# Will this change to a Trainium2 kernel pass its check?

The kernel runs 3 model parts in a row (unet, mamba780, pythia1b) on the 8 cores of one Trainium2 chip. It is written with Tile and Bass and kept as a source tree under src/, which a build step joins into one file. The check builds it, runs it in the instruction-level simulator with the race detector on, and compares the outputs with a reference. The source before the change passes.

## The change

~~~diff
--- a/src/mamba/layer.py
+++ b/src/mamba/layer.py
@@ -1,6 +1,6 @@
 from concourse import mybir
 from src.common.exchange import gather, scatter
-from src.mamba import prep, project, rows, setup, tail
+from src.mamba import mix, prep, project, rows, setup, tail
 from src.mamba.config import CH, GROUP
 ROWS = "rows"
 def enter(k):
@@ -14,10 +14,12 @@
     words = mybir.dt.int32
     gather(k.tc, [(a["ma.pays"][:, :, :].bitcast(words), a["ma.pay"][:, :].bitcast(words), "R p n -> S p R n", None)])
     prep.wrap(k)
-    tail.finish(k, lambda s: rows.partial(k, s, 0, 12))
+    tail.finish(k, lambda s, part: rows.partial(k, s, 0, 4) if part else mix.rest(k, s))
+def more_rows(k, s, part):
+    rows.partial(k, s, *((4, 7), (7, 12))[part])
 def exchange_rows(k):
     a = k.arena
-    scatter(k.tc, a["ma.parts"][:, :, :], a["ma.part"][:, :, :, :].rearrange("p s i c -> p (s i c)"), "R p (S x) -> S p R x", stream=ROWS)
+    scatter(k.tc, a["ma.parts"][:, :, :], a["ma.part"][:, :, :].rearrange("p s x -> p (s x)"), "R p (S x) -> S p R x", stream=ROWS)
 def finish_rows(k, s):
     rows.finish(k, s, k.vpid)
 def last(k):
--- a/src/mamba/mix.py
+++ b/src/mamba/mix.py
@@ -1,46 +1,86 @@
 from concourse import mybir
+from src.common.pe import group
 from src.common.pe import turn as turn_tiles
-from src.mamba.config import POS, SEG, VAL
-from src.mamba.plan import G_O
+from src.common.arena import F32
+from src.mamba.config import HEADS, IN, POS, SEG, TAIL, VAL
+from src.mamba.plan import G_O, SQUARES
 ALU = mybir.AluOpType
-TURN, SUM = (2, 3), (6, 7, 2)
-def turn(k, s, m, soft, faded, fades):
+ACT = mybir.ActivationFunctionType
+TURN, LAST = (2, 3), 6
+GATE, SUM, SQ = (0, 1), (6, 7, 2), 5
+REST = POS - TAIL
+def turn(k, s, m, soft):
     nc, a = k.nc, k.arena
     T, V, uc, vd, dt, half = nc.tensor, nc.vector, a["ma.uc"], a["ma.vd"], a["ma.dt"], a.half(TURN[m % 2])
     s.act.hold(T, soft[m])
     if m == 2:
         s.dve.hold(T, s.values[0])
-    n = s.pe.up(turn_tiles(T, half, (uc[:, m, 128 * i : 128 * i + 128] for i in range(3)), a["ident"][:, :]))
-    fades(m)
-    s.pe.hold(V, n)
+    s.pe.hold(V, s.pe.up(turn_tiles(T, half, (uc[:, m, 128 * i : 128 * i + 128] for i in range(3)), a["ident"][:, :])))
     heads = lambda ap: ap.rearrange("p i (h e) -> p i h e", e=64)
     step = dt[:, :, 2 * m : 2 * m + 2].unsqueeze(3).to_broadcast([128, 3, 2, 64])
     src = half[:, 0:POS].rearrange("p (i c) -> p i c", i=3)
     s.values.append(s.dve.up(V.tensor_tensor(out=heads(vd[:, :, 128 * m : 128 * m + 128]), in0=heads(src), in1=step, op=ALU.mult)))
-def heads(k, s, m, faded):
+def spans(tail):
+    return [(SEG[i + 1] - TAIL, SEG[i + 1]) if tail else (SEG[i], SEG[i + 1] - TAIL) for i in range(3)]
+def fade(k, s, first, last, tail):
+    a, V = k.arena, k.nc.vector
+    for lo, hi in spans(tail):
+        part = a["ma.fade"][:, first:last, lo:hi]
+        n = s.dve.up(V.tensor_tensor(out=part, in0=part, in1=a["ma.link"][:, lo:hi].unsqueeze(1).to_broadcast([128, last - first, hi - lo]), op=ALU.mult))
+    return n
+def heads(k, s, m, tail):
     a, T = k.arena, k.nc.tensor
-    vd, fade = a["ma.vd"], a["ma.fade"]
-    s.dve.hold(T, max(s.values[m], faded[2 * m + 1]))
+    bank, at = (a.bank[LAST], TAIL * m) if tail else (a.bank[SUM[m]], 0)
     for b in (0, 1):
         head = 2 * m + b
-        for i in range(3):
-            out = a.bank[SUM[m]][64 * b : 64 * b + 64, 128 * i : POS]
-            ins = T.matmul(out, lhsT=vd[:, i, 64 * head : 64 * head + 64], rhs=fade[:, head, SEG[i] : SEG[i + 1]], start=i == 0, stop=i == 2)
-    s.sums.append(s.pe.up(ins))
-def gate(k, s, m, gated):
+        for i, (lo, hi) in enumerate(spans(tail)):
+            out = bank[64 * b : 64 * b + 64, at : at + TAIL] if tail else bank[64 * b : 64 * b + 64, 128 * i : REST]
+            ins = T.matmul(out, lhsT=a["ma.vd"][:, i, 64 * head : 64 * head + 64], rhs=a["ma.fade"][:, head, lo:hi], start=i == 0, stop=i == 2)
+    return s.pe.up(ins), bank[:, at : at + (TAIL if tail else REST)]
+def gate(k, s, m, summed, sums, cols, gated):
     nc, a = k.nc, k.arena
     V, A = nc.vector, nc.scalar
     uc, sg, y, y2, yg, col = (a["ma." + n] for n in ("uc", "sg", "y", "y2", "yg", "col"))
-    s.pe.hold(V, s.sums[m])
-    s.dve.up(V.scalar_tensor_tensor(out=y2[:, m, :], in0=uc[:, m, :], scalar=a["ma.skip"][:, m : m + 1], in1=a.bank[SUM[m]][:, 0:POS], op0=ALU.mult, op1=ALU.add))
+    s.pe.hold(V, summed)
+    s.dve.up(V.scalar_tensor_tensor(out=y2[:, m, cols], in0=uc[:, m, cols], scalar=a["ma.skip"][:, m : m + 1], in1=sums, op0=ALU.mult, op1=ALU.add))
     s.dve.chain(V)
-    s.act.hold(V, gated[m])
-    n = s.dve.up(V.tensor_tensor(out=y[:, m, :], in0=y2[:, m, :], in1=sg[:, m, :], op=ALU.mult))
-    s.dve.hold(A, n)
-    if m < VAL - 1:
-        s.act.up(A.activation(out=y2[:, m, :], in_=y[:, m, :], func=mybir.ActivationFunctionType.Square))
-    else:
-        s.dve.chain(V)
-        s.dve.up(V.tensor_tensor(out=y2[:, m, :], in0=y[:, m, :], in1=y[:, m, :], op=ALU.mult))
-    s.act.up(A.activation(out=yg[:, m, :], in_=y[:, m, :], func=mybir.ActivationFunctionType.Copy, scale=col[:, G_O + m : G_O + m + 1]))
+    s.act.hold(V, gated)
+    s.dve.hold(A, s.dve.up(V.tensor_tensor(out=y[:, m, cols], in0=y2[:, m, cols], in1=sg[:, m, cols], op=ALU.mult)))
+    s.act.up(A.activation(out=y2[:, m, cols], in_=y[:, m, cols], func=ACT.Square))
+    s.act.up(A.activation(out=yg[:, m, cols], in_=y[:, m, cols], func=ACT.Copy, scale=col[:, G_O + m : G_O + m + 1]))
+def rest(k, s):
+    nc, a = k.nc, k.arena
+    T, A, V, h, wz, sg, R, part = nc.tensor, nc.scalar, nc.vector, a["ma.h"], a["ma.wz"], a["ma.sg"], a["ma.R"], a["ma.part"]
+    scaled, gated, made, cols = [], [], [], slice(0, REST)
+    def project(m):
+        if m >= 2:
+            s.dve.hold(T, scaled[m - 2])
+        out = a.bank[GATE[m % 2]][:, 0:REST]
+        s.pe.hold(V, s.pe.up(group(T, out, ((wz[:, c, 128 * m : 128 * m + 128], h[:, c, cols]) for c in range(IN)))))
+        scaled.append(s.dve.up(V.tensor_tensor(out=sg[:, m, cols], in0=out, in1=R[:, cols], op=ALU.mult)))
+        s.dve.hold(A, scaled[m])
+        gated.append(s.act.up(A.activation(out=sg[:, m, cols], in_=sg[:, m, cols], func=ACT.Silu)))
+    for m in range(VAL):
+        faded = fade(k, s, 2 * m, 2 * m + 2, False)
+        project(m)
+        if m == VAL - 1:
+            s.pe.done(wz, h)
+        s.dve.hold(T, faded)
+        made.append(heads(k, s, m, False))
+    for m in range(VAL):
+        gate(k, s, m, *made[m], cols, gated[m])
+    s.act.hold(T)
+    acc = a.bank[SQ]
+    for i in range(3):
+        ins = group(T, acc[:, i : i + 1], ((a["ma.y2"][:, m, 128 * i : 128 * i + 128], a["ones"][:, 0:1]) for m in range(VAL)))
+    s.pe.hold(V, s.pe.up(ins))
+    s.dve.up(V.tensor_copy(out=part[:, :, :].bitcast(F32)[:, :, SQUARES // 2 : SQUARES // 2 + 3], in_=acc[:, 0:3].unsqueeze(1).to_broadcast([128, 8, 3])))
+    tensors = [a["ma." + n] for n in ("uc", "sg", "y", "y2", "yg", "vd", "fade", "link")]
+    s.pe.owns(a["ones"])
+    s.act.owns(a["ma.col"])
+    s.dve.owns(R, a["ma.skip"])
+    for line in (s.pe, s.act, s.dve):
+        line.owns(*tensors[0:5], *(a.bank[b] for b in SUM))
+    s.pe.owns(*tensors[5:7], *(a.bank[b] for b in (*GATE, SQ)))
+    s.dve.owns(*tensors[6:8], *(a.bank[b] for b in (*GATE, SQ)))
 
--- a/src/mamba/plan.py
+++ b/src/mamba/plan.py
@@ -1,6 +1,7 @@
 from src.common.arena import BF16, F32
-from src.mamba.config import IN, MINE, POS, VAL
+from src.mamba.config import GROUP, IN, MINE, POS, VAL
 ROWS = 35
+SQUARES = 3 * GROUP
 G_A, G_O, TAP = 0, 12, 15
 def tap(m, j):
     return TAP + 3 * j + m if m < VAL else TAP + 12 + 2 * j + m - VAL
@@ -20,11 +21,11 @@
         "u", at,
         ("ma.R3", [96, POS], BF16), ("ma.run", [6, POS], F32), ("ma.lo", [6, POS], BF16), ("ma.dtb", [128, 6], F32),
         ("ma.ss", [128, 3, 3], F32), ("ma.rs", [128, 3], F32), ("ma.dt", [128, 3, 6], F32), ("ma.dta", [128, 3, 6], F32), ("ma.d3", [128, 3, 18], BF16), ("ma.nrun", [128, 3, 6], F32),
-        ("ma.res", [128, 12, 24], BF16), ("ma.mid", [128, 12, 24], F32), ("ma.tot", [128, 27], F32), ("xp", [128, 16, 24], BF16),
-        ("ma.pay", [128, 342], BF16), ("ma.pays", [128, 8, 342], BF16),
+        ("ma.res", [128, 12, 24], BF16), ("ma.mid", [128, 12, 24], F32), ("ma.tot", [128, 24], F32), ("ma.rms", [128, 3], F32), ("xp", [128, 16, 24], BF16),
+        ("ma.pay", [128, 336], BF16), ("ma.pays", [128, 8, 336], BF16),
     )
-    a.pack("u", 32768, ("ma.part", [128, 8, 3, 192], BF16), *((f"ma.y1s{i}", [128, 192], BF16) for i in range(3)))
+    a.pack("u", 32768, ("ma.part", [128, 8, SQUARES + 6], BF16), *((f"ma.y1s{i}", [128, 192], BF16) for i in range(3)))
     a.pack("u", 32768, ("ma.half", [128, 4, 576], BF16), ("ma.total", [128, 576], F32))
-    a.pack("w2", 0, ("ma.parts", [128, 8, 576], BF16))
+    a.pack("w2", 0, ("ma.parts", [128, 8, SQUARES + 6], BF16))
     a.pack("u", 32768 + 2560 + 1536 + 1536 + 3072 + 4608 + 2048 + 1568, *((f"ma.y1.{i}", [128, 1536], BF16) for i in range(3)))
 
--- a/src/mamba/project.py
+++ b/src/mamba/project.py
@@ -2,7 +2,7 @@
 from src.common.pe import group
 from src.common.tables import EXP, SILU, SOFTPLUS, preload
 from src.mamba import decay, mix, plan, prep
-from src.mamba.config import GET, IN, POS, PUT, TAPS, VAL
+from src.mamba.config import GET, HEADS, IN, POS, PUT, TAIL, TAPS, VAL
 ALU = mybir.AluOpType
 ACT = mybir.ActivationFunctionType
 PROJ = (0, 1)
@@ -45,9 +45,19 @@
                 src = acc[:, SLOT[m], :]
                 s.dve.hold(A, mixed[m])
             soft[m] = s.act.up(A.activation(out=uc[:, m, :], in_=src, func=ACT.Silu))
-        def gates(m):
-            s.dve.hold(A, zs[m])
-            gated[m] = s.act.up(A.activation(out=sg[:, m, :], in_=sg[:, m, :], func=ACT.Silu))
+        def gates():
+            n, out = len(banks), sg[:, :, POS - TAIL : POS]
+            bank = a.bank[PROJ[n % 2]]
+            s.dve.hold(T, freed[n - 2])
+            for m in range(VAL):
+                ins = group(T, bank[:, TAIL * m : TAIL * m + TAIL], ((wz[:, c, 128 * m : 128 * m + 128], h[:, c, POS - TAIL : POS]) for c in range(IN)))
+            made = s.pe.up(ins)
+            def soften_gates():
+                s.pe.hold(V, made)
+                across = R[:, POS - TAIL : POS].unsqueeze(1).to_broadcast([128, VAL, TAIL])
+                s.dve.hold(A, s.dve.up(V.tensor_tensor(out=out, in0=bank[:, 0 : VAL * TAIL].rearrange("p (m t) -> p m t", t=TAIL), in1=across, op=ALU.mult)))
+                return s.act.up(A.activation(out=out, in_=out, func=ACT.Silu))
+            return soften_gates
         def links():
             s.act.hold(T, soft[GET])
             b0, b1 = a.bank[4], a.bank[5]
@@ -58,13 +68,10 @@
             s.act.up(A.copy(out=link[:, 0:384], in_=b0[:, 0:384]))
             s.act.up(A.copy(out=link[:, 384:768], in_=b1[:, 0:384]))
             return s.act.n
-        def fades(m):
-            for head in (2 * m, 2 * m + 1):
-                faded[head] = s.dve.up(V.tensor_tensor(out=fade[:, head, :], in0=fade[:, head, :], in1=link[:, :], op=ALU.mult))
         def spread(m):
             for head in (2 * m, 2 * m + 1):
                 decay.spread(k, s, head, ready, spent)
-        gated, faded, zs, turned = {}, {}, [], {}
+        turned = {}
         preload(k, SOFTPLUS)
         projected = decay.project(k, s)
         matmuls(wu, 128 * PUT)
@@ -92,36 +99,26 @@
         preload(k, SILU)
         soften(PUT)
         soften(GET)
-        matmuls(wz, 0)
-        matmuls(wz, 128)
+        soften_gates = gates()
         linked = links()
         convolve_pe(1, a.bank[3])
         soften(0)
         soften(1)
         s.act.hold(T, linked)
         convolve_pe(2, a.bank[5])
-        scale(sg[:, 0, :])
-        zs.append(freed[-1])
+        mix.turn(k, s, 0, soft)
+        soften(2)
+        mix.turn(k, s, 1, soft)
+        gated = soften_gates()
         s.act.hold(V, linked)
-        mix.turn(k, s, 0, soft, faded, fades)
-        soften(2)
-        scale(sg[:, 1, :])
-        zs.append(freed[-1])
-        mix.turn(k, s, 1, soft, faded, fades)
-        matmuls(wz, 256)
-        s.pe.done(wz, h)
-        mix.heads(k, s, 0, faded)
-        mix.turn(k, s, 2, soft, faded, fades)
-        mix.heads(k, s, 1, faded)
-        scale(sg[:, 2, :])
-        zs.append(freed[-1])
+        faded = mix.fade(k, s, 0, HEADS, True)
+        mix.turn(k, s, 2, soft)
+        s.dve.hold(T, max(faded, *s.values))
+        made = [mix.heads(k, s, m, True) for m in range(VAL)]
         for m in range(VAL):
-            gates(m)
-        mix.heads(k, s, 2, faded)
-        for m in range(VAL):
-            mix.gate(k, s, m, gated)
+            mix.gate(k, s, m, made[-1][0], made[m][1], slice(POS - TAIL, POS), gated)
         s.dve.owns(up)
-        s.pe.owns(diag, up, a["ma.wdt"], a["ones"], a["ones32"], a["upto"], a["eye"], a["sel"], a["mask"], a["ident"])
+        s.pe.owns(diag, up, wz, h, a["ma.wdt"], a["ones"], a["ones32"], a["upto"], a["eye"], a["sel"], a["mask"], a["ident"])
         s.act.owns(col)
         s.dve.owns(a["ma.na"], a["ma.per"], a["ma.rs"], a["ma.skip"], a["eye"], R, x, link, col)
         s.act.owns(link)
--- a/src/mamba/rows.py
+++ b/src/mamba/rows.py
@@ -1,44 +1,50 @@
 import concourse.bass as bass
 from concourse import mybir
+from src.common.arena import F32
+from src.common.norm import rsqrt
 from src.common.pe import group
-from src.mamba.config import GROUP, VAL
+from src.mamba.config import EPS, GROUP, INNER, VAL
+from src.mamba.plan import SQUARES
 ALU = mybir.AluOpType
-BANKS = (1, 2, 5, 6)
-RING = len(BANKS)
+BANKS = (5, 7)
 def partial(k, s, first, last):
     nc, a = k.nc, k.arena
-    T, A, V, yg, wo, part = nc.tensor, nc.scalar, nc.vector, a["ma.yg"], a["ma.wo"], a["ma.part"]
+    T, A, yg, wo, part = nc.tensor, nc.scalar, a["ma.yg"], a["ma.wo"], a["ma.part"]
     freed = s.rows
     for n in range(first, last):
         at, (i, n) = len(freed), divmod(n, 4)
-        bank = a.bank[BANKS[at % RING]]
-        if at >= RING:
-            line, count = freed[at - RING]
-            line.hold(T, count)
+        bank = a.bank[BANKS[at % 2]]
+        if at >= 2:
+            s.act.hold(T, freed[at - 2])
         terms = ((yg[:, m, 128 * i : 128 * i + 128], wo[:, m, 384 * n : 384 * n + 384]) for m in range(VAL))
-        e, line, copy = (V, s.dve, V.tensor_copy) if at % 2 else (A, s.act, A.copy)
-        s.pe.hold(e, s.pe.up(group(T, bank[:, 0:384], terms)))
-        freed.append((line, line.up(copy(out=part[:, 2 * n : 2 * n + 2, i, :], in_=bank[:, 0:384].rearrange("p (s c) -> p s c", c=GROUP)))))
-        line.owns(bank)
+        s.pe.hold(A, s.pe.up(group(T, bank[:, 0:384], terms)))
+        out = part[:, 2 * n : 2 * n + 2, GROUP * i : GROUP * i + GROUP]
+        freed.append(s.act.up(A.copy(out=out, in_=bank[:, 0:384].rearrange("p (s c) -> p s c", c=GROUP))))
+        s.act.owns(bank)
         s.pe.owns(bank)
-    s.pe.done(yg, wo)
-    for line in (s.act, s.dve):
-        line.done(part)
+    s.pe.owns(yg, wo)
+    s.act.owns(part)
 def finish(k, s, pid):
     nc, a = k.nc, k.arena
-    V, tot, parts, half, total = nc.vector, a["ma.tot"], a["ma.parts"], a["ma.half"], a["ma.total"]
+    V, tot, parts, half, total = nc.vector, a["ma.rms"], a["ma.parts"], a["ma.half"], a["ma.total"]
     up = s.dve.up
-    up(V.tensor_tensor(out=half[:, :, :], in0=parts[:, 0:4, :], in1=parts[:, 4:8, :], op=ALU.add))
+    squares = parts[:, :, :].bitcast(F32)[:, :, SQUARES // 2 : SQUARES // 2 + 3].rearrange("p r c -> p c r")
+    up(V.tensor_reduce(out=tot[:, :], in_=squares, axis=mybir.AxisListType.X, op=ALU.add))
+    s.dve.hold(nc.gpsimd)
+    rsqrt(k, s, tot[:, :], tot[:, :], EPS, 1.0 / INNER)
+    up(V.tensor_tensor(out=half[:, :, :], in0=parts[:, 0:4, 0:SQUARES], in1=parts[:, 4:8, 0:SQUARES], op=ALU.add))
     s.dve.chain(V)
     up(V.tensor_tensor(out=half[:, 0:2, :], in0=half[:, 0:2, :], in1=half[:, 2:4, :], op=ALU.add))
     s.dve.chain(V)
     up(V.tensor_tensor(out=total[:, :], in0=half[:, 0, :], in1=half[:, 1, :], op=ALU.add))
     s.dve.chain(V)
+    s.pool.hold(V)
     for i in range(3):
         y0 = a[f"y0.{i}"]
         up(V.scalar_tensor_tensor(
-            out=a[f"ma.y1s{i}"][:, :], in0=total[:, GROUP * i : GROUP * i + GROUP], scalar=tot[:, 24 + i : 25 + i], in1=y0[:, bass.ds(pid * GROUP, GROUP)], op0=ALU.mult, op1=ALU.add))
+            out=a[f"ma.y1s{i}"][:, :], in0=total[:, GROUP * i : GROUP * i + GROUP], scalar=tot[:, i : i + 1], in1=y0[:, bass.ds(pid * GROUP, GROUP)], op0=ALU.mult, op1=ALU.add))
         s.dve.done(a[f"ma.y1s{i}"])
         s.dve.owns(y0)
     s.dve.owns(tot, parts, half, total)
+    s.pool.owns(tot)
 
--- a/src/mamba/tail.py
+++ b/src/mamba/tail.py
@@ -7,9 +7,8 @@
 ALU = mybir.AluOpType
 PART, SUM = 3, 4
 N = 12 * TAIL
-SQ = TAIL + 3
 def squares(pay):
-    return pay.bitcast(F32)[..., N // 2 : N // 2 + SQ]
+    return pay.bitcast(F32)[..., N // 2 : N // 2 + TAIL]
 def partial(k):
     nc, a = k.nc, k.arena
     T, V, y2, yg, wo, ones, pay = nc.tensor, nc.vector, a["ma.y2"], a["ma.yg"], a["ma.wo"], a["ones"], a["ma.pay"]
@@ -17,13 +16,11 @@
     with k.sections.open("ma.partial") as s:
         tiles = range(VAL)
         group(T, bank[:, N : N + TAIL], ((ones[:, :], y2[:, m, last]) for m in tiles))
-        for i in range(3):
-            group(T, bank[:, N + TAIL + i : N + TAIL + i + 1], ((y2[:, m, 128 * i : 128 * i + 128], ones[:, 0:1]) for m in tiles))
         for n in range(12):
             ins = group(T, bank[:, TAIL * n : TAIL * n + TAIL], ((wo[:, m, 128 * n : 128 * n + 128], yg[:, m, last]) for m in tiles))
         s.pe.hold(V, s.pe.up(ins))
         s.dve.up(V.tensor_copy(out=pay[:, 0:N], in_=bank[:, 0:N]))
-        s.dve.up(V.tensor_copy(out=squares(pay[:, :]), in_=bank[:, N : N + SQ]))
+        s.dve.up(V.tensor_copy(out=squares(pay[:, :]), in_=bank[:, N : N + TAIL]))
         s.dve.done(pay)
         s.pe.owns(y2, yg, wo, ones)
         s.all_own(bank)
@@ -32,7 +29,7 @@
     T, V, pays, tot, xp, res = nc.tensor, nc.vector, a["ma.pays"], a["ma.tot"], a["xp"], a["ma.res"]
     bank = a.bank[SUM]
     with k.sections.open("ma.finish") as s:
-        fill(s)
+        fill(s, 0)
         preload(k, LOGS)
         s.pe.up(group(T, bank[:, 0:N], ((a["ident"][:, :], pays[:, r, 0:N]) for r in range(8))))
         s.dve.up(V.tensor_reduce(out=tot[:, :], in_=squares(pays[:, :, :]).rearrange("p r c -> p c r"), axis=mybir.AxisListType.X, op=ALU.add))
@@ -40,6 +37,7 @@
         rsqrt_act(k, s, tot[:, :], tot[:, :], 1.0 / INNER)
         s.act.hold(V)
         s.pe.hold(V)
+        fill(s, 1)
         sums = bank[:, 0:N].rearrange("p (n t) -> p n t", t=TAIL)
         scale = tot[:, 0:TAIL].unsqueeze(1).to_broadcast([128, 12, TAIL])
         mid = a["ma.mid"]
--- a/src/pythia/plan.py
+++ b/src/pythia/plan.py
@@ -28,6 +28,6 @@
         ("py.pT", [128, B], BF16), ("py.dg", [B, B], BF16), ("py.t", small, F32), ("py.mix", small, BF16), ("py.pre", [128, UP, B], F32), ("py.hid", [128, UP, B], BF16),
         ("py.xb", [128, IN, B], F32), ("py.part", [128, IN, B], BF16), ("py.y", [128, IN, B], BF16),
     )
-    a.pack("u", 43136, ("py.all", [128, 8, IN * B], BF16))
+    a.pack("u", 43232, ("py.all", [128, 8, IN * B], BF16))
     a.pack("kv", 0, ("py.rowsout", [B, 2048], BF16))
 
--- a/src/schedule.py
+++ b/src/schedule.py
@@ -1,7 +1,7 @@
 from src.common import consts
 from src.common.exchange import collect
 from src.common.kit import Kit
-from src.common.warm import busy, warm
+from src.common.warm import warm
 from src.mamba import layer as mamba
 from src.mamba import load as mamba_load
 from src.mamba import plan as mamba_plan
@@ -73,10 +73,10 @@
     pythia_load.attention(k, ins, ("w_o",))
     pythia_load.down(k, ins, 1)
     pythia_load.down(k, ins, 2)
+    pythia.enter(k, lambda s, part: mamba.more_rows(k, s, part))
     mamba.exchange_rows(k)
     tc.no_sync_barrier()
     unet.store(k, outs)
-    pythia.enter(k, lambda s, part: busy(k, s, (3, 8)[part]))
     pythia.project(k)
     pythia.attention(k, lambda s: mamba.finish_rows(k, s))
     pythia.outputs(k)
~~~

## Review

The diff moves the main part of the gate, heads and squares into mix.rest, called from tail.finish through fill(s, part). Question: in src/mamba/tail.py, which banks, waits and owned tiles surround the fill call of the finish section, and does the partial section release y2 and yg?

~~~text
$ cat -n src/mamba/tail.py | sed -n '1,70p'
1	from concourse import mybir
2	from src.common.arena import F32
3	from src.common.norm import rsqrt_act
4	from src.common.pe import group
5	from src.common.tables import LOGS, preload
6	from src.mamba.config import INNER, POS, TAIL, VAL
7	ALU = mybir.AluOpType
8	PART, SUM = 3, 4
9	N = 12 * TAIL
10	SQ = TAIL + 3
11	def squares(pay):
12	    return pay.bitcast(F32)[..., N // 2 : N // 2 + SQ]
13	def partial(k):
14	    nc, a = k.nc, k.arena
15	    T, V, y2, yg, wo, ones, pay = nc.tensor, nc.vector, a["ma.y2"], a["ma.yg"], a["ma.wo"], a["ones"], a["ma.pay"]
16	    bank, last = a.bank[PART], slice(POS - TAIL, POS)
17	    with k.sections.open("ma.partial") as s:
18	        tiles = range(VAL)
19	        group(T, bank[:, N : N + TAIL], ((ones[:, :], y2[:, m, last]) for m in tiles))
20	        for i in range(3):
21	            group(T, bank[:, N + TAIL + i : N + TAIL + i + 1], ((y2[:, m, 128 * i : 128 * i + 128], ones[:, 0:1]) for m in tiles))
22	        for n in range(12):
23	            ins = group(T, bank[:, TAIL * n : TAIL * n + TAIL], ((wo[:, m, 128 * n : 128 * n + 128], yg[:, m, last]) for m in tiles))
24	        s.pe.hold(V, s.pe.up(ins))
25	        s.dve.up(V.tensor_copy(out=pay[:, 0:N], in_=bank[:, 0:N]))
26	        s.dve.up(V.tensor_copy(out=squares(pay[:, :]), in_=bank[:, N : N + SQ]))
27	        s.dve.done(pay)
28	        s.pe.owns(y2, yg, wo, ones)
29	        s.all_own(bank)
30	def finish(k, fill):
31	    nc, a = k.nc, k.arena
32	    T, V, pays, tot, xp, res = nc.tensor, nc.vector, a["ma.pays"], a["ma.tot"], a["xp"], a["ma.res"]
33	    bank = a.bank[SUM]
34	    with k.sections.open("ma.finish") as s:
35	        fill(s)
36	        preload(k, LOGS)
37	        s.pe.up(group(T, bank[:, 0:N], ((a["ident"][:, :], pays[:, r, 0:N]) for r in range(8))))
38	        s.dve.up(V.tensor_reduce(out=tot[:, :], in_=squares(pays[:, :, :]).rearrange("p r c -> p c r"), axis=mybir.AxisListType.X, op=ALU.add))
39	        s.dve.hold(nc.scalar)
40	        rsqrt_act(k, s, tot[:, :], tot[:, :], 1.0 / INNER)
41	        s.act.hold(V)
42	        s.pe.hold(V)
43	        sums = bank[:, 0:N].rearrange("p (n t) -> p n t", t=TAIL)
44	        scale = tot[:, 0:TAIL].unsqueeze(1).to_broadcast([128, 12, TAIL])
45	        mid = a["ma.mid"]
46	        s.dve.up(V.tensor_tensor(out=mid[:, :, :], in0=sums, in1=scale, op=ALU.mult))
47	        s.dve.chain(V)
48	        s.dve.up(V.tensor_tensor(out=xp[:, 0:12, :], in0=mid[:, :, :], in1=res[:, :, :], op=ALU.add))
49	        s.dve.chain(V)
50	        s.dve.up(V.tensor_copy(out=xp[:, 12:16, :], in_=xp[:, 0:4, :]))
51	        s.dve.done(xp)
52	        s.pe.owns(a["ident"])
53	        s.dve.owns(mid, res)
54	        s.all_own(pays, tot, bank)
~~~

Lines 34-54 open one ma.finish section; among its waits are s.dve.hold(nc.scalar), s.act.hold(V), s.pe.hold(V) and two s.dve.chain(V). In the change, mix.rest copies from bank 5 on V, and rows.partial then writes bank 5 from T, with no hold for its first two uses. Question: where in src are hold, chain, up, owns and done defined?

~~~text
$ grep -rnE 'def (hold|chain|up|owns|done|all_own|open|rsqrt_act|rsqrt|preload|group)\(' src
src/pythia/load.py:22:def up(k, ins):
src/common/norm.py:4:def rsqrt(k, s, out, src, eps, scale=None):
src/common/norm.py:13:def rsqrt_act(k, s, out, src, scale):
src/common/stream.py:21:    def group(self, name, rows, queue=None):
src/common/tables.py:3:def preload(k, name):
src/common/order.py:9:    def up(self, ins, by=1):
src/common/order.py:13:    def hold(self, engine, n=None):
src/common/order.py:17:    def owns(self, *tensors):
src/common/order.py:19:    def done(self, *tensors):
src/common/order.py:21:    def chain(self, engine):
src/common/order.py:29:    def all_own(self, *tensors):
src/common/order.py:38:    def open(self, name):
src/common/pe.py:1:def group(T, out, terms, first=True, last=True):
~~~

The listing places up, hold, owns, done, chain and open in src/common/order.py. Question: does hold make the named engine wait for the line's own count?

~~~text
$ cat -n src/common/order.py | sed -n '1,75p'
1	from contextlib import contextmanager
2	SETS = 6
3	LINES = ("pe", "act", "dve", "pool", "aux")
4	def views(tensors):
5	    return [t[:] for t in {t.name: t for t in tensors}.values()]
6	class Count:
7	    def __init__(self, tc, name):
8	        self.sem, self.n, self.tensors, self.early = tc.alloc_semaphore(name), 0, [], {}
9	    def up(self, ins, by=1):
10	        ins.then_inc(self.sem, by)
11	        self.n += by
12	        return self.n
13	    def hold(self, engine, n=None):
14	        n = self.n if n is None else n
15	        if n > 0:
16	            engine.wait_ge(self.sem, n)
17	    def owns(self, *tensors):
18	        self.tensors += tensors
19	    def done(self, *tensors):
20	        self.early.setdefault(self.n, []).extend(tensors)
21	    def chain(self, engine):
22	        self.hold(engine)
23	class Section:
24	    def __init__(self, counts):
25	        for c in counts:
26	            c.n, c.tensors, c.early = 0, [], {}
27	        self.pe, self.act, self.dve, self.pool, self.aux = counts
28	        self.rows, self.values, self.sums = [], [], []
29	    def all_own(self, *tensors):
30	        for c in (self.pe, self.act, self.dve, self.pool, self.aux):
31	            if c.n:
32	                c.owns(*tensors)
33	class Sections:
34	    def __init__(self, tc):
35	        self.tc, self.turn = tc, 0
36	        self.sets = [[Count(tc, f"{line}{i}") for line in LINES] for i in range(SETS)]
37	    @contextmanager
38	    def open(self, name):
39	        counts = self.sets[self.turn % SETS]
40	        self.turn += 1
41	        done, s, nc = {}, Section(counts), self.tc.nc
42	        with self.tc.tile_critical(name=name, done=done):
43	            yield s
44	            for c, engine in zip(counts, (nc.tensor, nc.scalar, nc.vector, nc.gpsimd)):
45	                if c.n in c.early and c.tensors:
46	                    c.hold(engine)
47	                    c.up(engine.nop())
48	            for c in counts:
49	                for n, tensors in sorted({**c.early, **({c.n: c.early.get(c.n, []) + c.tensors} if c.n else {})}.items()):
50	                    done[(c.sem, n)] = views(tensors)
~~~

The same listing places rsqrt and rsqrt_act in src/common/norm.py, and line 40 of tail.py calls the second. Question: which engines wait in rsqrt_act, and does T wait on V in either helper?

~~~text
$ cat -n src/common/norm.py | sed -n '1,40p'
1	from concourse import mybir
2	ALU = mybir.AluOpType
3	ACT = mybir.ActivationFunctionType
4	def rsqrt(k, s, out, src, eps, scale=None):
5	    P = k.nc.gpsimd
6	    n, w = out.shape[0], out.free_size()
7	    first, op = (0.0, ALU.max) if scale is None else (scale, ALU.mult)
8	    s.pool.up(P.tensor_scalar(out=out, in0=src, scalar1=first, scalar2=eps, op0=op, op1=ALU.add))
9	    s.pool.chain(P)
10	    power = k.arena["power"]
11	    s.pool.owns(power)
12	    return s.pool.up(P.tensor_tensor(out=out, in0=out, in1=power[0:n, 0:w], op=ALU.pow))
13	def rsqrt_act(k, s, out, src, scale):
14	    A, eps = k.nc.scalar, k.arena["eps5"]
15	    s.act.up(A.activation(out=out, in_=src, func=ACT.Ln, bias=eps[0 : out.shape[0], :], scale=scale))
16	    s.act.chain(A)
17	    s.act.owns(eps)
18	    return s.act.up(A.activation(out=out, in_=out, func=ACT.Exp, scale=-0.5))
~~~

Count.hold puts a wait on the named engine for this line's count, so s.pe.hold(V) makes V wait for T; chain calls hold with that same count, and lines 43-50 enter the tiles in the section's done dictionary by semaphore and count. rsqrt_act has no wait on T. Hazards named: bank 5 (V read, then T write), bytes of the larger ma.part and ma.parts, ma.tot and ma.pays placement, and more_rows inside pythia.enter. Question: what does the ma plan place, and at which offsets?

~~~text
$ cat -n src/mamba/plan.py | sed -n '1,40p'
1	from src.common.arena import BF16, F32
2	from src.mamba.config import IN, MINE, POS, VAL
3	ROWS = 35
4	G_A, G_O, TAP = 0, 12, 15
5	def tap(m, j):
6	    return TAP + 3 * j + m if m < VAL else TAP + 12 + 2 * j + m - VAL
7	def weights(a):
8	    a.pack("w1", 0, ("ma.wu", [128, IN, MINE + 256], BF16), ("ma.wz", [128, IN, MINE], BF16), ("ma.h", [128, IN, POS], BF16))
9	    a.pack("w2", 0, ("ma.wdt", [128, IN, 6], BF16), ("ma.wo", [128, VAL, 1536], BF16))
10	    a.pack(
11	        "vec", 2560,
12	        ("ma.rows", [ROWS, 128], BF16), ("ma.col", [128, ROWS], F32), ("ma.head", [1, 18], BF16), ("ma.per", [128, 18], F32), ("ma.skip", [128, 3], F32), ("ma.na", [128, 6], F32),
13	    )
14	def place(a):
15	    at = a.pack("u", 32768, ("ma.junk", [128, 1280], BF16), ("ma.dg", [128, 3, 128], F32), ("ma.R", [128, POS], F32), ("ma.x", [128, 2, POS], F32))
16	    at = a.pack("u", at, ("ma.acc", [128, VAL, POS], F32), ("ma.diag", [128, 8, 128], BF16), ("ma.up", [128, 2, POS + 4], BF16))
17	    at = a.pack("u", at, ("ma.uc", [128, VAL + 2, POS], BF16), ("ma.sg", [128, VAL, POS], BF16), ("ma.vd", [128, 3, MINE], BF16), ("ma.link", [128, 768], BF16))
18	    at = a.pack("u", at, ("ma.fade", [128, 6, 768], BF16), ("ma.y", [128, VAL, POS], BF16), ("ma.y2", [128, VAL, POS], BF16), ("ma.yg", [128, VAL, POS], BF16))
19	    a.pack(
20	        "u", at,
21	        ("ma.R3", [96, POS], BF16), ("ma.run", [6, POS], F32), ("ma.lo", [6, POS], BF16), ("ma.dtb", [128, 6], F32),
22	        ("ma.ss", [128, 3, 3], F32), ("ma.rs", [128, 3], F32), ("ma.dt", [128, 3, 6], F32), ("ma.dta", [128, 3, 6], F32), ("ma.d3", [128, 3, 18], BF16), ("ma.nrun", [128, 3, 6], F32),
23	        ("ma.res", [128, 12, 24], BF16), ("ma.mid", [128, 12, 24], F32), ("ma.tot", [128, 27], F32), ("xp", [128, 16, 24], BF16),
24	        ("ma.pay", [128, 342], BF16), ("ma.pays", [128, 8, 342], BF16),
25	    )
26	    a.pack("u", 32768, ("ma.part", [128, 8, 3, 192], BF16), *((f"ma.y1s{i}", [128, 192], BF16) for i in range(3)))
27	    a.pack("u", 32768, ("ma.half", [128, 4, 576], BF16), ("ma.total", [128, 576], F32))
28	    a.pack("w2", 0, ("ma.parts", [128, 8, 576], BF16))
29	    a.pack("u", 32768 + 2560 + 1536 + 1536 + 3072 + 4608 + 2048 + 1568, *((f"ma.y1.{i}", [128, 1536], BF16) for i in range(3)))
~~~

The squares and rows matmuls both pass through group in src/common/pe.py, to which the earlier listing pointed at line 1. Question: does group or turn carry a wait on T that would order a write of bank 5 after the copy on V?

~~~text
$ cat -n src/common/pe.py | sed -n '1,30p'
1	def group(T, out, terms, first=True, last=True):
2	    terms = list(terms)
3	    for n, (lhs, rhs) in enumerate(terms):
4	        ins = T.matmul(out, lhsT=lhs, rhs=rhs, start=first and n == 0, stop=last and n == len(terms) - 1)
5	    return ins
6	def turn(T, half, tiles, ident, width=128, at=0):
7	    for n, tile in enumerate(tiles):
8	        ins = T.transpose(out=half[0 : tile.shape[1], at + width * n : at + width * n + tile.shape[0]], in_=tile, identity=ident)
9	    return ins
~~~

The change puts rows.partial with banks 5 and 7 into the section opened by pythia.enter, and changes py.all to offset 43232. Question: which lines of src take the fill argument, use bank tuples, or pack tiles into u and w2?

~~~text
$ grep -rnE 'fill\(|, fill|busy|a\.pack\(|^[A-Z, ]+ = \(?[0-9]|a\.bank\[[0-9]|SLOT' src
src/mamba/mix.py:6:TURN, SUM = (2, 3), (6, 7, 2)
src/mamba/config.py:1:POS, CH, INNER = 384, 1536, 3072
src/mamba/config.py:4:HEADS, HEAD = 6, 64
src/mamba/config.py:8:TAPS = 4
src/mamba/config.py:9:EPS = 1e-5
src/mamba/config.py:10:TAIL = 24
src/mamba/config.py:11:SEG = (0, 384, 640, 768)
src/mamba/tail.py:8:PART, SUM = 3, 4
src/mamba/tail.py:9:N = 12 * TAIL
src/mamba/tail.py:30:def finish(k, fill):
src/mamba/tail.py:35:        fill(s)
src/mamba/decay.py:7:DT, COL, ROW = 2, 3, 2
src/mamba/project.py:8:PROJ = (0, 1)
src/mamba/project.py:9:SLOT = {PUT: 1, GET: 2, 0: 0}
src/mamba/project.py:27:            u, out, tap = x[:, len(mixed) % 2, :], acc[:, SLOT[m], :], lambda j: col[:, plan.tap(m, j) : plan.tap(m, j) + 1]
src/mamba/project.py:45:                src = acc[:, SLOT[m], :]
src/mamba/project.py:53:            b0, b1 = a.bank[4], a.bank[5]
src/mamba/project.py:98:        convolve_pe(1, a.bank[3])
src/mamba/project.py:102:        convolve_pe(2, a.bank[5])
src/mamba/rows.py:6:BANKS = (1, 2, 5, 6)
src/mamba/plan.py:3:ROWS = 35
src/mamba/plan.py:8:    a.pack("w1", 0, ("ma.wu", [128, IN, MINE + 256], BF16), ("ma.wz", [128, IN, MINE], BF16), ("ma.h", [128, IN, POS], BF16))
src/mamba/plan.py:9:    a.pack("w2", 0, ("ma.wdt", [128, IN, 6], BF16), ("ma.wo", [128, VAL, 1536], BF16))
src/mamba/plan.py:10:    a.pack(
src/mamba/plan.py:15:    at = a.pack("u", 32768, ("ma.junk", [128, 1280], BF16), ("ma.dg", [128, 3, 128], F32), ("ma.R", [128, POS], F32), ("ma.x", [128, 2, POS], F32))
src/mamba/plan.py:16:    at = a.pack("u", at, ("ma.acc", [128, VAL, POS], F32), ("ma.diag", [128, 8, 128], BF16), ("ma.up", [128, 2, POS + 4], BF16))
src/mamba/plan.py:17:    at = a.pack("u", at, ("ma.uc", [128, VAL + 2, POS], BF16), ("ma.sg", [128, VAL, POS], BF16), ("ma.vd", [128, 3, MINE], BF16), ("ma.link", [128, 768], BF16))
src/mamba/plan.py:18:    at = a.pack("u", at, ("ma.fade", [128, 6, 768], BF16), ("ma.y", [128, VAL, POS], BF16), ("ma.y2", [128, VAL, POS], BF16), ("ma.yg", [128, VAL, POS], BF16))
src/mamba/plan.py:19:    a.pack(
src/mamba/plan.py:26:    a.pack("u", 32768, ("ma.part", [128, 8, 3, 192], BF16), *((f"ma.y1s{i}", [128, 192], BF16) for i in range(3)))
src/mamba/plan.py:27:    a.pack("u", 32768, ("ma.half", [128, 4, 576], BF16), ("ma.total", [128, 576], F32))
src/mamba/plan.py:28:    a.pack("w2", 0, ("ma.parts", [128, 8, 576], BF16))
src/mamba/plan.py:29:    a.pack("u", 32768 + 2560 + 1536 + 1536 + 3072 + 4608 + 2048 + 1568, *((f"ma.y1.{i}", [128, 1536], BF16) for i in range(3)))
src/mamba/prep.py:3:from src.common.warm import busy
src/mamba/prep.py:8:RES, SCALE = 5, 6
src/mamba/prep.py:9:CUT = 768
src/mamba/prep.py:33:        busy(k, s, 14)
src/mamba/prep.py:45:        s.act.done(h, *a.bank[0:5])
src/mamba/prep.py:46:        s.dve.done(h, *a.bank[0:5])
src/mamba/prep.py:61:        s.pe.owns(*a.bank[0:6])
(116 lines in all)
~~~

Neither group nor turn waits. ma.R lies at 32768 + 2560 + 1536 = 36864 for 1536 bytes, and changed ma.part spans 32768 to 42080, since 8 * 582 * 2 = 9312; mix.rest uses both in one section. Question: does an arena lookup claim bytes?

~~~text
$ cat -n src/common/arena.py | sed -n '1,80p'
1	from concourse import mybir
2	BF16 = mybir.dt.bfloat16
3	F32 = mybir.dt.float32
4	SIZE = {BF16: 2, F32: 4}
5	ZONES = {}
6	_cursor = 0
7	for _name, _bytes in (
8	    ("const", 6656),
9	    ("vec", 4608),
10	    ("keep", 12544),
11	    ("w1", 33792),
12	    ("w2", 9376),
13	    ("w3", 32768),
14	    ("kv", 24576),
15	    ("u", 88448),
16	):
17	    ZONES[_name] = (_cursor, _bytes)
18	    _cursor += _bytes
19	TOTAL = _cursor
20	BANKS = 8
21	def bytes_of(shape, dtype):
22	    n = SIZE[dtype]
23	    for d in shape[1:]:
24	        n *= d
25	    return (n + 31) // 32 * 32
26	class Arena:
27	    def __init__(self, nc):
28	        self.nc, self.t = nc, {}
29	        nc.alloc_sbuf_tensor("arena", [128, TOTAL], mybir.dt.uint8)
30	        self.base = nc.sbuf_base - TOTAL
31	        self.bank = [nc.alloc_psum_tensor(f"bank{i}", [128, 512], F32) for i in range(BANKS)]
32	    def pack(self, zone, start, *rows):
33	        first, room = ZONES[zone]
34	        for name, shape, dtype in rows:
35	            assert name not in self.t, name
36	            self.t[name] = self.nc.alloc_sbuf_tensor_at(name.replace(".", "_"), list(shape), dtype, offset=self.base + first + start)
37	            start += bytes_of(shape, dtype)
38	            assert start <= room, f"{name} ends at {start} of {room} bytes in zone {zone}"
39	        return start
40	    def __getitem__(self, name):
41	        return self.t[name]
42	    def half(self, i):
43	        return self.bank[i][:, :].bitcast(BF16)
~~~

Arena tensors and banks are fixed at build; parts needs 9312 of the 9376 bytes of w2, so it fits. Bank 5 is still open. mix.rest now reads wz and h later than before. Question: in src/schedule.py, are loads or unet calls issued between project and the ma.finish section, and what follows pythia.enter?

~~~text
$ cat -n src/schedule.py | sed -n '30,90p'
30	    pythia_setup.blank(k)
31	    unet_load.vectors(k, ins)
32	    consts.scan(k)
33	    consts.select(k)
34	    unet.enter(k)
35	    behind(a["un.ab0"])
36	    unet_load.conv(k, ins, "un.w2", "unet_w_c2")
37	    pythia_load.keys(k, ins, 0)
38	    unet_load.columns(k, ins)
39	    warm(k, "warm1", 10)
40	    unet.conv1(k)
41	    pythia_setup.turn_keys(k, 0)
42	    behind(a["un.ab1"])
43	    unet_load.attention(k, ins)
44	    unet_load.output(k, ins)
45	    mamba_load.vectors(k, ins)
46	    pythia_load.vectors(k, ins)
47	    unet_setup.columns(k)
48	    warm(k, "warm2", 14, 4)
49	    unet.conv2(k)
50	    unet_setup.cut(k)
51	    warm(k, "warm3", 30, 4)
52	    behind(a["un.ab0"])
53	    mamba_load.steps(k, ins)
54	    mamba_load.inputs(k, ins)
55	    mamba_load.outputs(k, ins)
56	    pythia_load.keys(k, ins, 1)
57	    unet.attention(k)
58	    unet.finish(k)
59	    mamba_setup.vectors(k, 5)
60	    pythia_setup.turn_keys(k, 1)
61	    pythia_setup.vectors(k, 3)
62	    warm(k, "warm5", 4)
63	    behind(a["un.y0s3"])
64	    pythia_load.attention(k, ins, ("w_q", "w_k", "w_v"))
65	    pythia_load.up(k, ins)
66	    pythia_load.cache(k, ins)
67	    mamba.enter(k)
68	    mamba.body(k)
69	    pythia_load.down(k, ins, 0)
70	    mamba.share(k)
71	    pythia_setup.receive(k)
72	    behind(a["ma.pay"])
73	    pythia_load.attention(k, ins, ("w_o",))
74	    pythia_load.down(k, ins, 1)
75	    pythia_load.down(k, ins, 2)
76	    mamba.exchange_rows(k)
77	    tc.no_sync_barrier()
78	    unet.store(k, outs)
79	    pythia.enter(k, lambda s, part: busy(k, s, (3, 8)[part]))
80	    pythia.project(k)
81	    pythia.attention(k, lambda s: mamba.finish_rows(k, s))
82	    pythia.outputs(k)
83	    collect(tc, pythia.last(k), *mamba.last(k))
84	    warm(k, "warm6", 18)
85	    mamba.store(k, outs)
86	    pythia.store(k, outs)
~~~

The schedule hunk of the diff hands more_rows to pythia.enter, where rows.partial begins again at banks 5 and 7. Question: where is the enter function under src/pythia, which sections does it open, and which banks and fill calls stand there?

~~~text
$ grep -rnE 'def |sections.open|bank\[|fill|busy|^[A-Z]+.* = .*[0-9]' src/pythia
src/pythia/norm.py:8:SUMS = 6
src/pythia/norm.py:9:def run(k, fill):
src/pythia/norm.py:13:    bank = a.bank[SUMS]
src/pythia/norm.py:16:    with k.sections.open("py.norm") as s:
src/pythia/norm.py:19:        s.pe.hold(V, s.pe.up(group(T, bank[:, 0:B], ((ones[:, :], xp[:, t, :]) for t in range(IN)))))
src/pythia/norm.py:20:        fill(s, 0)
src/pythia/norm.py:21:        up(V.tensor_scalar_mul(mean[:, :], bank[:, 0:B], 1.0 / CH))
src/pythia/norm.py:27:        s.pe.hold(A, s.pe.up(group(T, bank[:, B : 2 * B], ((ones[:, :], x2[:, t % 12, :]) for t in range(IN)))))
src/pythia/norm.py:28:        rsqrt_act(k, s, var[:, :], bank[:, B : 2 * B], 1.0 / CH)
src/pythia/norm.py:30:        fill(s, 1)
src/pythia/norm.py:45:def residual(k):
src/pythia/norm.py:49:    with k.sections.open("py.residual") as s:
src/pythia/config.py:1:B, CH, PAST = 24, 2048, 128
src/pythia/config.py:2:IN = CH // 128
src/pythia/config.py:3:HEAD = 256
src/pythia/config.py:4:PART = HEAD // 128
src/pythia/config.py:5:UP = 1024 // 128
src/pythia/config.py:6:EPS = 1e-5
src/pythia/config.py:7:SCALE = 0.0625
src/pythia/config.py:8:DOWN = (0, 3, 6, 8)
src/pythia/layer.py:2:def enter(k, fill):
src/pythia/layer.py:3:    norm.run(k, fill)
src/pythia/layer.py:4:def project(k):
src/pythia/layer.py:7:def attention(k, aside):
src/pythia/layer.py:9:def outputs(k):
src/pythia/layer.py:11:def last(k):
src/pythia/layer.py:14:def store(k, outs):
src/pythia/mlp.py:7:HID, OUT = 5, 6
src/pythia/mlp.py:8:PARTS = ((0, 3), (3, 8), (8, 8))
src/pythia/mlp.py:9:def hidden(k, s, part):
src/pythia/mlp.py:12:    bank = a.bank[HID]
src/pythia/mlp.py:14:        ins = group(T, bank[:, B * n : B * n + B], ((w[:, t, 128 * n : 128 * n + 128], hm[:, t, :]) for t in range(IN)))
src/pythia/mlp.py:21:        s.dve.up(V.tensor_tensor(out=pre[:, :, :], in0=bank[:, 0 : UP * B].rearrange("p (n b) -> p n b", b=B), in1=bias, op=ALU.add))
src/pythia/mlp.py:28:def outputs(k):
src/pythia/mlp.py:31:    bank = a.bank[OUT]
src/pythia/mlp.py:32:    with k.sections.open("py.outputs") as s:
src/pythia/mlp.py:37:                T.matmul(bank[:, B * n : B * n + B], lhsT=w, rhs=hid[:, t, :], start=n == t == 0, stop=False, skip_group_check=True)
src/pythia/mlp.py:41:                ins = T.matmul(bank[:, B * n : B * n + B], lhsT=wo[:, t, 128 * n : 128 * n + 128], rhs=mix[:, t, :], start=False, stop=last, skip_group_check=True)
src/pythia/mlp.py:43:        s.act.up(A.copy(out=part[:, :, :].rearrange("p n b -> p (n b)"), in_=bank[:, 0 : IN * B]))
src/pythia/setup.py:6:KEYS = (5, 6, 7)
(90 lines in all)
~~~

Between the copy on V and the bank 5 write on T, the lines read so far put no wait on T for that copy. Question: which lines of lib/concourse name the race detector?

~~~text
$ grep -rnE '[Rr]ace.?(detect|condition)|detect_race|write.after.read|WAR\b' lib/concourse
(library or docs, not printed)
~~~

more_rows stands in py.norm, which uses bank 6, and race detection is on by default in bass.py line 1412. schedule.py puts pythia_load.down(k, ins, 0) at line 69, between body and share. Question: do the pythia tiles packed in src/pythia/plan.py put the down weights over ma.wz at w1 15360 or ma.h at 24576?

~~~text
$ cat -n src/pythia/plan.py | sed -n '1,35p'
1	from src.common.arena import BF16, F32
2	from src.pythia.config import B, DOWN, HEAD, IN, PART, PAST, UP
3	VECTORS = (("g_a", IN), ("b_a", IN), ("g_m", IN), ("b_m", IN), ("b_o", IN), ("b_down", IN), ("b_up", UP), ("b_q", PART), ("b_k", PART), ("b_v", PART))
4	ROWS = sum(n for _, n in VECTORS)
5	def at(name):
6	    first = 0
7	    for n, rows in VECTORS:
8	        if n == name:
9	            return first, first + rows
10	        first += rows
11	def weights(a):
12	    a.pack("w3", 0, *((f"py.{n}", [128, IN, HEAD], BF16) for n in ("wq", "wk", "wv")), ("py.wo", [128, PART, 2048], BF16))
13	    a.pack("kv", 0, ("py.keys", [128, PART, B, PAST], BF16), ("py.v", [128, B, HEAD], BF16))
14	    a.pack("w3", 0, *((f"py.raw{i}", [128, B // 2, HEAD], BF16) for i in (0, 1)))
15	    a.pack("u", 0, ("py.wup", [128, IN, 1024], BF16))
16	    a.pack("w1", 0, *((f"py.wdown{i}", [128, DOWN[i + 1] - DOWN[i], 2048], BF16) for i in range(3)))
17	    a.pack(
18	        "vec", 3200,
19	        ("py.rows", [ROWS, 128], BF16), ("py.col", [128, ROWS], F32), ("py.turn", [128, 2], BF16), ("py.bq", [128, PART], F32),
20	    )
21	def place(a):
22	    small = [128, PART, B]
23	    a.pack(
24	        "u", 59456,
25	        ("py.x2", [128, 12, B], BF16), ("py.mean", [128, B], F32), ("py.var", [128, B], F32), ("py.c", [128, IN, B], F32), ("py.cm", [128, IN, B], F32),
26	        ("py.ha", [128, IN, B], BF16), ("py.hm", [128, IN, B], BF16), ("py.q", small, BF16), ("py.k", small, BF16), ("py.vn", small, F32), ("py.kq", small, F32),
27	        ("py.sT", [128, B], F32), ("py.nm", [B, 1], F32), ("py.tot", [B, 1], F32), ("py.e", [B, PAST + 1], F32), ("py.p", [B, PAST + 1], BF16),
28	        ("py.pT", [128, B], BF16), ("py.dg", [B, B], BF16), ("py.t", small, F32), ("py.mix", small, BF16), ("py.pre", [128, UP, B], F32), ("py.hid", [128, UP, B], BF16),
29	        ("py.xb", [128, IN, B], F32), ("py.part", [128, IN, B], BF16), ("py.y", [128, IN, B], BF16),
30	    )
31	    a.pack("u", 43136, ("py.all", [128, 8, IN * B], BF16))
32	    a.pack("kv", 0, ("py.rowsout", [B, 2048], BF16))
~~~

src/pythia/plan.py closes the weight hazard: wdown0 takes 3 * 2048 * 2 = 12288 bytes of w1, below ma.wz at 15360, and the two later parts are loaded after share in schedule.py. The bank 5 hazard stays unguarded on the lines read. Question: does the check report that write of T against the read on V?

## Verdict

1. The change moves most of the Mamba sums, gates and squares into mix.rest, run by fill(s, 0) inside ma.finish. fill(s, 1) then runs rows.partial(k, s, 0, 4) in the same section.
2. Before, the squares were made in bank 3 in section ma.partial, and the section end released that bank. Row partials ran in other banks.
3. Now T writes squares to bank 5 and V copies acc[:, 0:3] into ma.part. rows.partial starts with an empty s.rows and BANKS = (5, 7), so its first matmul writes bank 5, columns 0 to 383, with no hold on T.
4. order.py lines 13-16 make the named engine wait: s.pe.hold(V) and s.act.hold(V) bind V. rsqrt_act and group put no wait on T. The last T wait in mix.rest, s.act.hold(T), precedes the squares matmuls. Nothing orders the copy on V before the new write on T.
5. Bank 7 is closed: V reads it before the y product, A waits for that, and T waits for A.
6. Memory: wdown0 ends at 12288, below ma.wz at 15360. ma.parts takes 9312 of 9376 bytes. ma.part and y1s end at 43232, where py.all now begins. In ma.finish, A waits for the V reads of ma.R before it copies into ma.part.
7. Still open: slot order in py.norm, which now stands before the row exchange, and the detector's own rules, which were not read. The bank 5 hazard weighs most, likely a data race.

Forecast: data race.

## The check

~~~text
tile_stack_unet_mamba780_pythia1b.py: 45 modules, 1946 lines
E   concourse.bass_interp.WorkerRaceCondition: Worker process crashed during simulation: 1 (exit code 1), 2 (exit code 1), 3 (exit code 1), 4 (exit code 1), 5 (exit code 1), 6 (exit code 1), 7 (exit code 1), 8 (exit code 1)
E   Worker 1 raised bass_rust.PsumBankConflict: PSUM bank conflict (core 0): PE WRITE(bank5) and the earlier DVE READ(bank5) both use PSUM bank 5, partitions 0-31, and nothing orders them: the earlier instruction is DVE instruction #264 and engine PE is only synchronized with DVE instructions through #263. Two engines may not access one 2048-byte PSUM bank within the same 32-partition quadrant at the same time, reads included and whether or not their bytes overlap (here partitions 0-127 on DVE and 0-127 on PE): the bank is one single-ported RAM per partition and the hardware does not arbitrate. On trn2 the NEFF runs to completion and NRT reports TRAINIUM_NC_ERROR_TYPE_PSUM_COLLISION (NRT_EXEC_COMPLETED_WITH_ERR, code 1004), a colliding read can return corrupted data and a colliding Activation or DVE write is mostly dropped; measured for every pairing of a PE write, an Activation read or write and a DVE read or write in one block, clean across quadrants and across banks. Order the two with a semaphore wait, or put them on different banks. (neuron-cc's scheduler fences such pairs, in a
E   Prior Instruction I-2652 : DVE TensorCopy wait:S[pe3]>=12 out=[dt.float32@timed_kernel/ma_part_247_set+288:[[2328, 128], [291, 8], [1, 3]]] in=[dt.float32@bank5_set:[[512, 128], [0, 8], [1, 3]]]  update:S[dve3]++1 layer=timed_kernel
E   Current Instruction I-2669 :  PE Matmult out=[dt.float32@bank5_set:[[512, 128], [1, 384]]] in=[dt.bfloat16@timed_kernel/ma_wo_208_set:[[4608, 128], [1, 384]], dt.bfloat16@timed_kernel/ma_yg_229_set:[[1152, 128], [1, 128]]] start_tensor_calc=True stop_tensor_calc=False tile_size=(128, 128) tile_position=(0, 0)  layer=timed_kernel
E   Prior READ AP: PhysicalAccessPattern(ap=[[512, 128], [0, 8], [1, 3]], offset=0, dtype=dt.float32, dynamic_ap_info=None, memref='bank5', memsetref='bank5_set', shape_register=None, bass_ap=None)
E   Current WRITE AP: PhysicalAccessPattern(ap=[[512, 128], [1, 384]], offset=0, dtype=dt.float32, dynamic_ap_info=None, memref='bank5', memsetref='bank5_set', shape_register=None, bass_ap=None)
E   Prior Instruction Traceback:
E     File "test_sim_stack_unet_mamba780_pythia1b.py", line 1161, in test_tile_stack_unet_mamba780_pythia1b
E       _rtest()
E     File "test_sim_stack_unet_mamba780_pythia1b.py", line 867, in test_tile_stack_unet_mamba780_pythia1b
E       _ret = tile_stack_unet_mamba780_pythia1b_kernel(tc, ins, outs)
E     File "src/main.py:16, in tile_stack_unet_mamba780_pythia1b_kernel
E       schedule__run(tc, ins, outs)
E     File "src/schedule.py:70, in schedule__run
E       mamba_layer__share(k)
E     File "src/mamba/layer.py:17, in mamba_layer__share
E       mamba_tail__finish(k, lambda s, part: mamba_rows__partial(k, s, 0, 4) if part else mamba_mix__rest(k, s))
E     File "src/mamba/tail.py:32, in mamba_tail__finish
E       fill(s, 0)
E     File "src/mamba/layer.py:17, in <lambda>
E       mamba_tail__finish(k, lambda s, part: mamba_rows__partial(k, s, 0, 4) if part else mamba_mix__rest(k, s))
E     File "src/mamba/mix.py:77, in mamba_mix__rest
E       s.dve.up(V.tensor_copy(out=part[:, :, :].bitcast(common_arena__F32)[:, :, mamba_plan__SQUARES // 2 : mamba_plan__SQUARES // 2 + 3], in_=acc[:, 0:3].unsqueeze(1).to_broadcast([128, 8, 3])))
E   Current Instruction Traceback:
E     File "test_sim_stack_unet_mamba780_pythia1b.py", line 1161, in test_tile_stack_unet_mamba780_pythia1b
E       _rtest()
E     File "test_sim_stack_unet_mamba780_pythia1b.py", line 867, in test_tile_stack_unet_mamba780_pythia1b
E       _ret = tile_stack_unet_mamba780_pythia1b_kernel(tc, ins, outs)
E     File "src/main.py:16, in tile_stack_unet_mamba780_pythia1b_kernel
E       schedule__run(tc, ins, outs)
E     File "src/schedule.py:70, in schedule__run
E       mamba_layer__share(k)
E     File "src/mamba/layer.py:17, in mamba_layer__share
E       mamba_tail__finish(k, lambda s, part: mamba_rows__partial(k, s, 0, 4) if part else mamba_mix__rest(k, s))
E     File "src/mamba/tail.py:40, in mamba_tail__finish
E       fill(s, 1)
E     File "src/mamba/layer.py:17, in <lambda>
E       mamba_tail__finish(k, lambda s, part: mamba_rows__partial(k, s, 0, 4) if part else mamba_mix__rest(k, s))
E     File "src/mamba/rows.py:20, in mamba_rows__partial
E       s.pe.hold(A, s.pe.up(common_pe__group(T, bank[:, 0:384], terms)))
E     File "src/common/pe.py:4, in common_pe__group
E       ins = T.matmul(out, lhsT=lhs, rhs=rhs, start=first and n == 0, stop=last and n == len(terms) - 1)
E   (The other workers' errors are in this exception's `raised`, and on stderr.)
1 failed
~~~

## Finding the cause

The check answered that bank 5 races: T is synchronized with V through #263, and the copy on V is #264. That copy stands in mix.rest, where T is already bound as nc.tensor. Question: does the check pass once T waits for the count of that copy?

The message names a PE write of bank 5 against an earlier DVE read of it. The read is the tensor_copy of acc[:, 0:3] into ma.part at the end of mix.rest (src/mamba/mix.py:77 in the trace), where SQ = 5. The write is the first matmul of rows.partial, called from fill(s, 1), with BANKS = (5, 7). s.rows is empty then, so rows.partial puts no hold on T for its first two groups. The last written wait of T, s.act.hold(T), comes before the squares matmuls, and T is synchronized with DVE only through #263, while the copy is #264. The change set this off with SQ = 5 and the new copy in mix.rest together with bank 5 in BANKS. The cure is a wait of T for the count of the copy.

~~~diff
--- a/src/mamba/mix.py
+++ b/src/mamba/mix.py
@@ -74,7 +74,7 @@
     for i in range(3):
         ins = group(T, acc[:, i : i + 1], ((a["ma.y2"][:, m, 128 * i : 128 * i + 128], a["ones"][:, 0:1]) for m in range(VAL)))
     s.pe.hold(V, s.pe.up(ins))
-    s.dve.up(V.tensor_copy(out=part[:, :, :].bitcast(F32)[:, :, SQUARES // 2 : SQUARES // 2 + 3], in_=acc[:, 0:3].unsqueeze(1).to_broadcast([128, 8, 3])))
+    s.dve.hold(T, s.dve.up(V.tensor_copy(out=part[:, :, :].bitcast(F32)[:, :, SQUARES // 2 : SQUARES // 2 + 3], in_=acc[:, 0:3].unsqueeze(1).to_broadcast([128, 8, 3]))))
     tensors = [a["ma." + n] for n in ("uc", "sg", "y", "y2", "yg", "vd", "fade", "link")]
     s.pe.owns(a["ones"])
     s.act.owns(a["ma.col"])
~~~

The bank 5 conflict should go away, since T now waits for DVE's copy before the matmuls of rows.partial. The check likely passes. The unread parts, chiefly rows.finish on the pool engine and the row exchange after py.norm, are the remaining risk.

~~~text
tile_stack_unet_mamba780_pythia1b.py: 45 modules, 1946 lines
E   concourse.bass_interp.WorkerFailure: Worker process crashed during simulation: 1 (exit code 1), 3 (exit code 1), 6 (exit code 1), 7 (exit code 1), 8 (exit code 1)
E   Worker 1 raised bass_rust.NonfiniteError: timed_kernel/ma_part_247 has 1 nan elements, 0.0013423539518900344%
E   caused by RuntimeError: in instruction I-2839: OpDebugInfo(OpDebugInfoData { op_name: None, tensorizer_id: None, filename: Some("tile_stack_unet_mamba780_pythia1b.py"), lineno: Some(24), bass_funcname: Some("common_exchange__scatter"), kernel_name: Some("test_tile_stack_unet_mamba780_pythia1b:timed_kernel"), 
E   (The other workers' errors are in this exception's `raised`, and on stderr.)
1 failed
~~~

The check did not pass, but the bank 5 message is gone; scatter now reports 1 NaN in ma.part, whose tail holds F32 squares in a BF16 tile. The diff context shows share passing int32 views to gather. Question: what does scatter in src/common/exchange.py do with element types and shapes?

~~~text
$ cat -n src/common/exchange.py | sed -n '1,60p'
1	from concourse import mybir
2	from concourse.replica_groups import get_cc_xor_peer_info
3	CORES = 8
4	GROUPS = [list(range(8))]
5	ARRIVALS = 16
6	def gather(tc, *parts, stream=None, many=False):
7	    sends = [send for part in parts for send in part]
8	    with tc.collective(replica_groups=GROUPS, shared_outs=[send[0] for send in sends], sems=len(parts) + many, stream=stream) as cc:
9	        own = cc.sems[-1] if many else None
10	        counts = [
11	            sum(cc.remote_dma_broadcast_einops(dst, src, remote_sem=sem, repeat=pattern, sizes=sizes, local_sem=own) for dst, src, pattern, sizes in part)
12	            for sem, part in zip(cc.sems, parts)
13	        ]
14	        for sem, n, part in zip(cc.sems, counts, parts):
15	            assert n == ARRIVALS * len(part)
16	            cc.wait_inc(sem, n, acquire=[send[0] for send in part])
17	        if many:
18	            cc.wait_inc(own, len(sends) * tc.nc.gpsimd.remote_dma_broadcast_local_sem_inc, acquire_for_writing=[send[1] for send in sends], block_collective=True)
19	def scatter(tc, dst, src, pattern, stream=None):
20	    with tc.collective(replica_groups=GROUPS, shared_outs=[dst], sems=1, stream=stream) as cc:
21	        n = cc.remote_dma_broadcast_einops(dst, src, remote_sem=cc.sems[0], rearrange=pattern)
22	        cc.wait_inc(cc.sems[0], n, acquire=[dst])
23	def collect(tc, *parts):
24	    with tc.collective(replica_groups=GROUPS, shared_outs=[p[0] for p in parts], sems=len(parts), stream="to core 0", alternate_barrier_sems=True) as cc:
25	        for arm in tc.SwitchCoreId([mybir.EngineType.Pool], n=128):
26	            rank = arm.logical % CORES
27	            if not rank:
28	                cc.wait_entry_barrier(synchronizes=[])
29	            for sem, (buffer, source, place) in zip(cc.sems, parts):
30	                if rank:
31	                    to = get_cc_xor_peer_info(arm.logical, rank)
32	                    cc.remote_dma(place(rank), source, remote_sem=sem, pid=to.peer_pid, routing_id=to.peer_routing_id, dma_engine_mask=to.peer_dma_mask)
33	                else:
34	                    arrivals = sum(get_cc_xor_peer_info(arm.logical, r).peer_dma_mask.bit_count() for r in range(1, CORES))
35	                    cc.wait_inc(sem, arrivals, acquire=[buffer])
~~~

The same result leaves open how the row exchange forms its views. Question: in src/mamba/layer.py, which views do share and exchange_rows pass, and are the words views of share bitcast before or after indexing?

~~~text
$ cat -n src/mamba/layer.py | sed -n '1,40p'
1	from concourse import mybir
2	from src.common.exchange import gather, scatter
3	from src.mamba import mix, prep, project, rows, setup, tail
4	from src.mamba.config import CH, GROUP
5	ROWS = "rows"
6	def enter(k):
7	    prep.run(k)
8	    setup.blank(k)
9	def body(k):
10	    project.run(k)
11	def share(k):
12	    a = k.arena
13	    tail.partial(k)
14	    words = mybir.dt.int32
15	    gather(k.tc, [(a["ma.pays"][:, :, :].bitcast(words), a["ma.pay"][:, :].bitcast(words), "R p n -> S p R n", None)])
16	    prep.wrap(k)
17	    tail.finish(k, lambda s, part: rows.partial(k, s, 0, 4) if part else mix.rest(k, s))
18	def more_rows(k, s, part):
19	    rows.partial(k, s, *((4, 7), (7, 12))[part])
20	def exchange_rows(k):
21	    a = k.arena
22	    scatter(k.tc, a["ma.parts"][:, :, :], a["ma.part"][:, :, :].rearrange("p s x -> p (s x)"), "R p (S x) -> S p R x", stream=ROWS)
23	def finish_rows(k, s):
24	    rows.finish(k, s, k.vpid)
25	def last(k):
26	    a = k.arena
27	    def part(i):
28	        rows = a[f"ma.y1.{i}"]
29	        return rows[:, :], a[f"ma.y1s{i}"][:, :], lambda r: rows[:, GROUP * r : GROUP * r + GROUP]
30	    return [part(i) for i in range(3)]
31	def store(k, outs):
32	    a, q = k.arena, k.nc.sync
33	    rows = lambda i, cols: outs[1][128 * i : 128 * i + 128, cols]
34	    with k.tc.If(k.pid == 0):
35	        for i in range(3):
36	            q.dma_start(out=rows(i, slice(0, GROUP)), in_=a[f"ma.y1s{i}"][:, :])
37	        for i in range(3):
38	            q.dma_start(out=rows(i, slice(GROUP, CH)), in_=a[f"ma.y1.{i}"][:, GROUP:CH])
~~~

scatter in exchange.py passes both views on unchanged, and exchange_rows passes BF16 views at layer.py line 22, while share bitcasts to int32 at lines 14-15. A row of ma.part has 582 BF16 elements, so it bitcasts to 291 words. Question: does the check pass with int32 views in exchange_rows?

The message says that scatter's instruction I-2839 reads ma.part and finds 1 nan element. 0.00134 percent is 1 of 128 * 582 = 74496, so the source is seen as BF16 elements of one 582-wide slice. The change widened ma.part to SQUARES + 6 columns, and mix.rest writes three F32 sums into the last six through bitcast(F32). exchange_rows at src/mamba/layer.py:22 still passes the BF16 view. The low half of a finite F32 number, taken as BF16, can have the bits of a NaN, and the check for finite numbers likely refuses that. share at layer.py:14-15 sends ma.pay, which also carries F32 sums, as int32. The same views belong in exchange_rows; the bytes sent stay the same.

~~~diff
--- a/src/mamba/layer.py
+++ b/src/mamba/layer.py
@@ -19,7 +19,8 @@
     rows.partial(k, s, *((4, 7), (7, 12))[part])
 def exchange_rows(k):
     a = k.arena
-    scatter(k.tc, a["ma.parts"][:, :, :], a["ma.part"][:, :, :].rearrange("p s x -> p (s x)"), "R p (S x) -> S p R x", stream=ROWS)
+    words = mybir.dt.int32
+    scatter(k.tc, a["ma.parts"][:, :, :].bitcast(words), a["ma.part"][:, :, :].bitcast(words).rearrange("p s x -> p (s x)"), "R p (S x) -> S p R x", stream=ROWS)
 def finish_rows(k, s):
     rows.finish(k, s, k.vpid)
 def last(k):
~~~

The NaN report on ma.part in scatter should go away, as int32 elements hold no NaN and the bytes stay the same. The check likely passes; rows.finish, which reads the squares back as F32, has not yet run to its end in any printed output.

~~~text
tile_stack_unet_mamba780_pythia1b.py: 45 modules, 1947 lines
Relative error of output 0 in the simulator: 3.826e-03
Relative error of output 1 in the simulator: 5.786e-03
Relative error of output 2 in the simulator: 6.755e-03
1 passed
~~~

The fix was run again with one part left out at a time (lines of the changed kernel):
- src/mamba/layer.py:22: needed; without it: E   concourse.bass_interp.WorkerFailure: Worker process crashed during simulation: 1 (exit code 1), 4 (exit code 1)
- src/mamba/mix.py:77: needed; without it: E   concourse.bass_interp.WorkerRaceCondition: Worker process crashed during simulation: 1 (exit code 1), 2 (exit code 1), 3 (exit code 1), 4 (exit code 1), 5 (exit code 1), 6 (exit code 1), 7 (exit c

## Why

In ma.finish, mix.rest ends with a V copy that reads the squares from bank 5 into ma.part. rows.partial, called by fill(s, 1), then writes bank 5 from T with no hold, as s.rows is empty. The first run reported this pair; leaving out the hold at mix.py:77 brought a WorkerRaceCondition back.

The first try slipped in expecting a likely pass: exchange_rows still sent ma.part, which now carries F32 squares, as BF16, and scatter reported a NaN, without printing which element. With int32 views the check passed.

In these runs the first bank 5 write of rows.partial in ma.finish failed without a wait of T for the V copy before it and held with one; before the change and in the passing version, rows.partial likewise holds T for its own earlier copy when it reuses a bank within one section.

Read before the verdict: src/mamba/tail.py:1-70, src/common/order.py:1-75, src/common/norm.py:1-40, src/mamba/plan.py:1-40, src/common/pe.py:1-30, src/common/arena.py:1-80, src/schedule.py:30-90, src/pythia/plan.py:1-35.
